# Will this change to a Trainium2 kernel pass its check?

The kernel runs 3 model parts in a row (pythia, phi, minicpm) on the 8 cores of one Trainium2 chip. It is written with Tile and Bass and kept as a source tree under src/, which a build step joins into one file. The check builds it, runs it in the instruction-level simulator with the race detector on, and compares the outputs with a reference. The source before the change passes.

## The change

~~~diff
--- a/src/minicpm/loads.py
+++ b/src/minicpm/loads.py
@@ -2,7 +2,7 @@
 from src.common.stream import Load
 from src.common.transpose import as_row, load_columns
 from src.common.weights import Sliced, model_slices
-from src.minicpm.config import BL, C, KT_F, ROW_COS, ROW_GC, ROW_SIN, WD_CUTS, WD_EARLY, WQ_CUTS
+from src.minicpm.config import C, KT_F, ROW_COS, ROW_GC, ROW_SIN, WD_CUTS, WD_EARLY, WQ_CUTS
 FLIGHT = 4
 def load_small(k):
     load_columns(k, k.gat, "g_a")
@@ -32,11 +32,7 @@
     w_kv = Load(k.wkv, (k.wkv[:], model_slices(k.ins["w_kv"], 0, 20)))
     k.stream.run("front", [w_q[0], w_uk, w_kv, *w_q[1:]])
 def load_cache(k):
-    k.lat = [*k.lat_first]
-    k.stream.run("cache", [_rot(k, 0), _latents(k, 0), _latents(k, 1), _rot(k, 1), _latents(k, 2)])
-def load_last_latents(k):
-    k.lat.append(k.lat_last)
-    k.stream.run("latents", [_latents(k, BL - 1)])
+    k.stream.run("cache", [_rot(k, 0), _latents(k, 0), _latents(k, 1), _rot(k, 1), *(_latents(k, i) for i in (2, 3))])
 def load_absorbed(k, after):
     w_uv = k.ins["w_uv"].rearrange("(p k) h e -> p (k h e)", p=P)
     w_o = k.ins["w_o"].rearrange("(j q c) n -> q j (c n)", j=4, c=5)
--- a/src/minicpm/plan.py
+++ b/src/minicpm/plan.py
@@ -13,7 +13,7 @@
     gate_up=5, squares=7, turned_hid=(0, 1, 3, 4), shares=(2, 7, 0), out=6,
 )
 IDLE = dict(
-    latents=(0, 1), queries=(4, 2), received=(2, 1), keys_2a=(6, 1), keys_2b=(4, 1),
+    latents=(0, 0), queries=(4, 1), received=(2, 1), keys_2a=(6, 1), keys_2b=(4, 1),
     keys_3a=(6, 1), tail=(3, 1), context=(2, 1), before_fetch=(5, 4), mix=(2, 8), w_o=(1, 1), x2=(0, 8),
     activation=(2, 4),
     hid=(2, 1), shares=(0, 6),
@@ -27,12 +27,11 @@
     live("phi.out", "mix", xs=[B, NL])
     live("phi.v", "query", wq=[[P, (b - a) * 480 + 32] for a, b in WQ_CUTS.cuts], gat=[P, 1, KD], wkv=[P, KD, KV])
     live("phi.v", "head", wuk=[P, 2, HL * HE], rows=[1, ROW_END])
-    live("phi.v", "keys", rot=[[P, 32, ROT]] * 2)
+    live("phi.down", "keys", rot=[[P, 32, ROT]] * 2)
     live("phi.out", "mix", wuv=[P, 2, H, HE])
     live("phi.out", "mix", wo=[P, 4, 5, NL])
     live("keys", "ffn", wg=WG_CUTS.tiles(FL, 2))
-    live("phi.v", "attention", lat_first=[[P, ST, C]] * (BL - 1))
-    live("phi.down", "attention", lat_last=[P, ST, C])
+    live("phi.down", "attention", lat=[[P, ST, C]] * BL)
     live("phi.down", "query", wukt=[HE, HL, 2, P], rope=[P, ROT], sel4=[B, BL])
     live("phi.down", "query", F32, cs=[P, 2], nsin=[P, 1], m7=[B, 2])
     live("phi.down", "keys", sel=[B, BL, 64])
--- a/src/phi/config.py
+++ b/src/phi/config.py
@@ -5,7 +5,8 @@
 NT = T // P
 ROT = 16
 GROUP = 4
-DOWN_EARLY = 8
+DOWN_EARLY = 6
 WUP_CUTS = Cuts((*((t, t + 1) for t in range(4)), *((t, t + 2) for t in range(4, KD, 2))))
 WQKV_CUTS = Cuts((t, t + 4) for t in range(0, KD, 4))
+QK_EARLY = 2
 
--- a/src/phi/loads.py
+++ b/src/phi/loads.py
@@ -2,18 +2,25 @@
 from src.common.heads import JT, bias_load, wo_loads
 from src.common.stream import Load
 from src.common.transpose import load_columns
-from src.phi.config import NT
+from src.common.weights import Sliced, model_slices
+from src.phi.config import NT, WQKV_CUTS
 def load_up(k):
     k.stream.run("phi_up", [*k.wup.loads(k.ins["w_up"]), bias_load(k)])
     load_columns(k, k.columns, "g_a", "b_a")
+def _qk(k, tiles, first):
+    weights = [k.ins["w_q"], k.ins["w_k"]]
+    cuts = WQKV_CUTS.cuts[first : first + len(tiles)]
+    return [Load(t, *((t[:, m], model_slices(w, *cut)) for m, w in enumerate(weights))) for t, cut in zip(tiles, cuts)]
+def load_qk_early(k):
+    k.stream.run("phi_qk", _qk(k, k.wqk_early, 0))
 def load_qkv(k, after):
+    k.wqk = Sliced(WQKV_CUTS, [*k.wqk_early, *k.wqk_late])
     angles = lambda name: k.ins[name][:, :].rearrange("(t p) c -> p t c", t=NT)
-    loads = k.wqk.loads(k.ins["w_q"], k.ins["w_k"])
-    loads.insert(2, Load(
+    small = Load(
         [k.cos, k.sin, k.bup], (k.cos[:], angles("cos")), (k.sin[:], angles("sin")),
         (k.bup[:], k.ins["b_up"][:].rearrange("(m j) -> m j", j=JT)),
-    ))
-    k.stream.run("phi_qkv", loads + k.wv.loads(k.ins["w_v"]), after)
+    )
+    k.stream.run("phi_qkv", [small, *_qk(k, k.wqk_late, len(k.wqk_early)), *k.wv.loads(k.ins["w_v"])], after)
 def _down(k, tiles, first):
     src = k.ins["w_down"][:, :].rearrange("(m j) n -> m j n", m=P)
     return [Load(t, (t[:], src[:, j, :])) for j, t in enumerate(tiles, first)]
--- a/src/phi/plan.py
+++ b/src/phi/plan.py
@@ -2,15 +2,15 @@
 from src.common.base import D, F32, KD, N_CORES, NL, P
 from src.common.heads import E, FL, HL, JT, NQ
 from src.common.norms import STATS
-from src.phi.config import DOWN_EARLY, GROUP, ROT, T, NT, WQKV_CUTS, WUP_CUTS
+from src.phi.config import DOWN_EARLY, GROUP, ROT, T, NT, QK_EARLY, WQKV_CUTS, WUP_CUTS
 def plan():
     live = Lives("phi")
     live.banks(spread=[3], up=[6, 7, 1, 5, 0, 4])
     live.banks(qk=[2, 6], v=[5, 0], turned_heads=[1, 4], scores=[2, 4, 6, 7], probs=[2, 6], values=[7, 2], mix=[6, 7])
     live.banks(chunk=[3, 1, 4, 5, 0, 6, 7, 6, 6])
-    live("pythia.down", "head", columns=[P, 2, KD])
-    live("pythia.down", "up", wup=WUP_CUTS.tiles(FL), bout=[P, 2, NL])
-    live("pythia.down", "v", bqkv=[P, 3, NL])
+    live("pythia.up", "head", columns=[P, 2, KD])
+    live("pythia.up", "up", wup=WUP_CUTS.tiles(FL), bout=[P, 2, NL])
+    live("pythia.up", "v", bqkv=[P, 3, NL])
     live("pythia.down", "qk", xg=[[P, KD, P + 2], [P, KD, P]])
     live("pythia.down", "up", F32, gbf=[P, KD, 2])
     live("pythia.down", "up", F32, stats=[P, N_CORES * NT * STATS])
@@ -19,7 +19,9 @@
     live("up", "qk", F32, copies=2, shifts=[P, GROUP, T])
     live("head", "up", s16=[[P, 2, NT]] * 2)
     live("head", "up", bup=[P, JT])
-    live("head", "qk", wqk=WQKV_CUTS.tiles(NQ, 2))
+    qk = [[P, 2, b - a, NQ] for a, b in WQKV_CUTS.cuts]
+    live("pythia.down", "v", wqk_early=qk[:QK_EARLY])
+    live("head", "v", wqk_late=qk[QK_EARLY:])
     live("head", "v", wv=WQKV_CUTS.tiles(NQ), cos=[P, NT, ROT], sin=[P, NT, ROT])
     live("up", "v", hT=[P, KD, T])
     live("up", "minicpm.query", wdown_first=[[P, D]] * DOWN_EARLY)
--- a/src/phi/weave.py
+++ b/src/phi/weave.py
@@ -77,8 +77,9 @@
     down_last(k, JT - 2)
 def out(k, following, prepare):
     k.part.append(k.part_last)
-    down_rest(k, 0)
+    down_rest(k, 0, 1)
+    arrival = finish_first(k, following)
     prepare()
-    down_rest(k, *range(1, CHUNKS - 1))
-    return finish_first(k, following)
+    down_rest(k, *range(2, CHUNKS - 1))
+    return arrival
 
--- a/src/pythia/down.py
+++ b/src/pythia/down.py
@@ -17,7 +17,7 @@
     )
 def down_freeing(k):
     i, acc = NT - 1, chunk_banks(k, CHUNKS)
-    features_first(k, acc, _hid(k, i), k.arena.by_claim(("pythia.wdown_first",), "phi.wqk", "phi.wv"))
+    features_first(k, acc, _hid(k, i), k.arena.by_claim(("pythia.wdown_first",), "phi.wqk_late", "phi.wv"))
     done = [*k.wdown[DOWN_FREED:], *k.wo, k.mixT, k.mixR, *k.hid[DOWN_FREED:]]
     last, owner = range(DOWN_FREED, JT), lambda rank: owns_rest(rank, i)
     chunks_last(k, "down3", acc, k.part[i], i, _hid(k, i), last, "a" * CHUNKS, owner, filled=done)
@@ -33,7 +33,7 @@
     for i in handed:
         scatter(k, f"sum{i}", k.recv[i], k.part[i])
     for i in handed:
-        sum_up(k, i, k.bsum[:], k.xres[i][:])
+        sum_up(k, i, k.bsum[:], k.xres[i][:], places=in_place(k.recv[i]))
         scale_twice(k, k.scaled[i], k.y[i], k.gain)
         k.dve.bn_stats(out=k.stats[:, i, :], in_=k.y[i][:])
         collect(k, i)
--- a/src/pythia/plan.py
+++ b/src/pythia/plan.py
@@ -39,6 +39,5 @@
     live("down", "sums", xres_first=[[P, NL]] * 2)
     live("down", "phi.down", y_handed=[[P, NL]] * 2)
     live("phi.up", "minicpm.keys", y_stored=[[P, NL]] * 2)
-    live("down", "sums", F32, four=[P, 4, NL], two=[P, 2, NL], one=[P, NL])
     return live
 
--- a/src/schedule.py
+++ b/src/schedule.py
@@ -23,9 +23,10 @@
     stage("pythia.head", pythia_head.head, pythia)
     stage("pythia.pass_two", pythia_weave.pass_two, pythia)
     stage("pythia.attend", pythia_weave.attend, pythia)
-    stage("pythia.up", pythia_up.up, pythia)
+    stage("pythia.up", phi_loads.load_up, phi)
+    pythia_up.up(pythia)
     stage("pythia.down", pythia_loads.load_residual, pythia, phi)
-    phi_loads.load_up(phi)
+    phi_loads.load_qk_early(phi)
     handed = len(phi.xg)
     pythia_down.down(pythia, range(0, 3))
     with block(pythia, pythia_down.traffic(pythia, phi), alternate=True):
@@ -44,10 +45,9 @@
         phi_weave.qk(phi)
         stage("phi.v", minicpm_loads.load_small, minicpm)
         minicpm_loads.load_front(minicpm)
-        minicpm_loads.load_cache(minicpm)
+        phi_weave.v(phi)
+        stage("phi.down", minicpm_loads.load_cache, minicpm)
         phi.stream.flush(late=True)
-        phi_weave.v(phi)
-        stage("phi.down", minicpm_loads.load_last_latents, minicpm)
         phi_weave.down(phi, lambda: minicpm_weave.begin(minicpm))
         settled = phi.exchange.settle()
         stage("phi.out", minicpm_loads.load_absorbed, minicpm, settled)
~~~

## Review

The change moves some Phi weight loads and some MiniCPM latent tiles to other stages and drops the scratch tiles four, two and one from src/pythia/plan.py. Which files and lines under src/common define the arena?

~~~text
$ grep -rnE 'def |^class ' src/common
src/common/partials.py:4:def chunk(w, c):
src/common/partials.py:6:def chunk_banks(k, count):
src/common/partials.py:8:def evacuate(k, engine, part, c, ps):
src/common/partials.py:10:def chunk_pipeline(k, name, depth, chunks, products, **done):
src/common/partials.py:19:def scatter(k, slot, recv, part):
src/common/partials.py:22:def in_place(recv):
src/common/partials.py:25:def sum_up(k, i, *terms, places=None):
src/common/transpose.py:3:def copy(k, engine, out, src):
src/common/transpose.py:5:def affine(k, engine, out, src, scale, bias):
src/common/transpose.py:10:def transposes(k, pairs, ident=None):
src/common/transpose.py:14:def by_identity(k, pairs, ident=None):
src/common/transpose.py:18:def turned_tiles(out, rows, t0):
src/common/transpose.py:24:def as_row(vector):
src/common/transpose.py:26:def load_rows(k, rows, *names):
src/common/transpose.py:30:def load_columns(k, columns, *names):
src/common/transpose.py:33:def gain_columns(k, out, rows, between=lambda: None):
src/common/transpose.py:39:def angle_columns(k, out, rows, width):
src/common/transpose.py:43:def spread_by_product(k, out, row):
src/common/handover.py:7:def landings(k, tiles):
src/common/handover.py:11:def out_rows(k, i):
src/common/handover.py:13:def hand_over(k, slot, x, y):
src/common/handover.py:16:def scale_twice(k, out, y, gain):
src/common/handover.py:21:def turn_own(k, out, rows):
src/common/handover.py:31:def hand_over_turned(k, slot, x, own):
src/common/handover.py:39:def collect(k, i):
src/common/handover.py:47:def deliver(k, slot, landing, pieces):
src/common/layer.py:6:class Program:
src/common/layer.py:7:    def __init__(self, ctx: ExitStack, tc, stages, plans):
src/common/layer.py:15:    def close(self):
src/common/layer.py:18:class Layer:
src/common/layer.py:19:    def __init__(self, program, name, ins, out):
src/common/layer.py:25:    def fresh(self, name):
src/common/layer.py:27:    def bank(self, name, shape, dtype=F32):
src/common/arena.py:9:class Spec:
src/common/arena.py:10:    def __init__(self, name, shape, dtype, born, dies, copies):
src/common/arena.py:15:class Family(list):
src/common/arena.py:16:    def __init__(self, shapes, wrap=list):
src/common/arena.py:19:class Lives:
src/common/arena.py:20:    def __init__(self, layer):
src/common/arena.py:22:    def banks(self, **turns):
(134 lines in all)
~~~

The list named src/common/partials.py lines 19 to 25 for scatter, in_place and sum_up. What does sum_up do with places left as None, and what memory does in_place hand it in exchange for the scratch tiles?

~~~text
$ cat -n src/common/partials.py | sed -n '1,60p'
1	from src.common.base import ALU, CHUNKS, CW, F32, N_CORES, P
2	from src.common.pipeline import Step, pipeline
3	from src.common.transpose import copy
4	def chunk(w, c):
5	    return w.rearrange("p (r c n) -> p c r n", r=N_CORES, c=CHUNKS)[:, c]
6	def chunk_banks(k, count):
7	    return [k.bank("chunk", [P, N_CORES, CW]) for _ in range(count)]
8	def evacuate(k, engine, part, c, ps):
9	    return copy(k, engine, part[:, :, c * CW : (c + 1) * CW], ps[:])
10	def chunk_pipeline(k, name, depth, chunks, products, **done):
11	    tiles, steps = chunk_banks(k, depth), []
12	    for n, (part, c) in enumerate(chunks):
13	        ps = tiles[n % depth]
14	        frees = [part] * all(part is not other for other, _ in chunks[n + 1 :])
15	        frees += [ps] * (n + depth >= len(chunks))
16	        empty = lambda part=part, c=c, ps=ps: evacuate(k, "a", part, c, ps)
17	        steps.append(Step(lambda n=n, ps=ps: products(n, ps[:]), [(k.act, empty)], frees))
18	    pipeline(k, name, steps, depth, **done)
19	def scatter(k, slot, recv, part):
20	    k.exchange.send(slot, (recv[:], part[:]), rearrange="R p S n -> S p R n")
21	    k.exchange.arrive(slot, recv)
22	def in_place(recv):
23	    pairs = recv[:, 4:8].rearrange("p c n -> p (c n)").bitcast(F32).rearrange("p (c n) -> p c n", c=2)
24	    return recv[:, 0:4], pairs, pairs[:, 0]
25	def sum_up(k, i, *terms, places=None):
26	    recv, (four, two, one) = k.recv[i], places or (k.four[:], k.two[:], k.one[:])
27	    add = lambda out, a, b: k.dve.tensor_tensor(out=out, in0=a, in1=b, op=ALU.add)
28	    k.exchange.arrivals_only(add(four, recv[:, 0:4], recv[:, 4:8]))
29	    add(two, four[:, 0:2], four[:, 2:4])
30	    add(one, two[:, 0], two[:, 1])
31	    for term in terms[:-1]:
32	        add(one, one, term)
33	    add(k.y[i][:], one, terms[-1])
~~~

in_place keeps the four in the receiving tile itself and the pairs as F32 over its upper half. The list also shows src/common/arena.py with Spec, Family and Lives. How does the arena place tiles, and open or release them at a stage?

~~~text
$ cat -n src/common/arena.py | sed -n '80,159p'
80	        block.place(start)
81	    return max(start + block.bytes for block, start in at.items())
82	def first_fit(blocks):
83	    placed, at = [], {}
84	    for new in blocks:
85	        lowest = 0
86	        for start, end, s in placed:
87	            if s.first <= new.last and new.first <= s.last:
88	                if lowest + new.bytes <= start:
89	                    break
90	                lowest = max(lowest, end)
91	        at[new] = lowest
92	        insort(placed, (lowest, lowest + new.bytes, new), key=lambda p: p[0])
93	    return at
94	class Arena:
95	    def __init__(self, ctx, tc, stages, plans):
96	        self.stages, self.now, self.layers = stages, -1, {}
97	        self.tiles = {name: tiles for plan in plans for name, tiles in plan.tiles.items()}
98	        self.turns = {name: turn for plan in plans for name, turn in plan.turns.items()}
99	        limit = tc.nc.sbuf_bytes_remaining // ALIGN * ALIGN
100	        height = pack([s for specs, _ in self.tiles.values() for s in specs], stages, limit)
101	        assert height <= limit, f"the plan needs {height} of {limit} bytes"
102	        self.sbuf = ctx.enter_context(tc.tile_pool(name="sbuf", bufs=1))
103	        self.psum = ctx.enter_context(tc.tile_pool(name="psum", bufs=1, space=PSUM))
104	    def serve(self, layer, name):
105	        self.layers.setdefault(name, []).append(layer)
106	    def enter(self, stage):
107	        self.now += 1
108	        assert self.stages[self.now] == stage, f"{stage} where {self.stages[self.now]} is due"
109	        for name, (specs, wrap) in self.tiles.items():
110	            plan, attribute = name.split(".")
111	            if specs[0].copies > 1:
112	                continue
113	            if specs[0].last == self.now - 1:
114	                for layer in self.layers[plan]:
115	                    delattr(layer, attribute)
116	            if specs[0].first == self.now:
117	                tile = wrap([self.place(s) for s in specs])
118	                for layer in self.layers[plan]:
119	                    setattr(layer, attribute, tile)
120	    def close(self):
121	        assert self.now == len(self.stages) - 1, f"ends in {self.stages[self.now]}"
122	    def place(self, spec):
123	        assert spec.first <= self.now <= spec.last, f"{spec.name} in {self.stages[self.now]}"
124	        at = spec.at + spec.taken % spec.copies * spec.stride
125	        spec.taken += 1
126	        return self.sbuf.tile(spec.shape, spec.dtype, name=spec.name, offset=at)
127	    def fresh(self, name):
128	        return self.place(self.tiles[name][0][0])
129	    def by_claim(self, names, *later):
130	        ours, takers = ([s for name in group for s in self.tiles[name][0]] for group in (names, later))
131	        meets = lambda a, b: a.at < b.at + b.bytes and b.at < a.at + a.bytes
132	        first = [next((n for n, t in enumerate(takers) if meets(s, t)), len(takers)) for s in ours]
133	        return sorted(range(len(first)), key=first.__getitem__)
134	    def bank(self, name, shape, dtype):
135	        turn = self.turns[name]
136	        turn.append(turn.pop(0))
137	        return self.psum.tile(shape, dtype, name=f"{name.replace('.', '_')}_b{turn[-1]}", offset=turn[-1] * BANK_BYTES)
~~~

The diff reorders src/phi/weave.py out, with finish_first ahead of prepare. What does down of Phi do before the change, and how does out begin?

~~~text
$ cat -n src/phi/weave.py | sed -n '1,80p'
1	from src.common.base import CHUNKS, P
2	from src.common.heads import JT, NQ, REST, mix_transpose, sum_biases
3	from src.common.partials import chunk_banks
4	from src.common.transpose import copy
5	from src.phi.attention import mix_values, scores, transpose_p, transpose_qk
6	from src.phi.config import NT
7	from src.phi.down import down_first, down_last, down_rest, finish_first, residual
8	from src.phi.loads import load_down, load_qkv, load_wo
9	from src.phi.norm import finish_stats, gains_as_tokens, normalize, spread_stats
10	from src.phi.qkv import angles, finish_qk, finish_v, project_qk, project_v
11	from src.phi.up import finish_up, open_up, project_up, save_up
12	def head(k, after):
13	    k.qk_acc, k.v_acc, k.s = ([None] * NT for _ in range(3))
14	    load_qkv(k, after)
15	    gains_as_tokens(k)
16	    finish_stats(k)
17	def up(k, beside):
18	    load_down(k)
19	    open_up(k)
20	    project_up(k, 0, 3)
21	    sum_biases(k)
22	    copy(k, "g", k.bupf[:], k.bup[:])
23	    angles(k)
24	    spread_stats(k)
25	    project_up(k, 3, 18)
26	    for g in range(5):
27	        normalize(k, g)
28	    beside()
29	    project_up(k, 18, 20, by_feature=True)
30	    save_up(k)
31	def qk(k):
32	    k.pool.memset(k.wo[2][REST:, :], 0.0)
33	    load_wo(k)
34	    project_qk(k, 0, 0, 1, 2, 3)
35	    project_qk(k, 1, 0)
36	    project_qk(k, 0, 4)
37	    finish_up(k, 0, 5)
38	    finish_qk(k, 0)
39	    finish_up(k, 5, 7)
40	    project_qk(k, 1, 1, 2)
41	    transpose_qk(k, 0)
42	    project_qk(k, 1, 3)
43	    scores(k, 0)
44	    project_qk(k, 1, 4)
45	def v(k):
46	    k.pool.memset(k.mix[:, :, NQ:], 0.0)
47	    k.pool.memset(k.mixR[REST:, :], 0.0)
48	    k.rest_of = lambda tt: k.mixR[:, tt * P : (tt + 1) * P]
49	    finish_qk(k, 1)
50	    project_v(k, 0, 0, 18)
51	    transpose_qk(k, 1)
52	    project_v(k, 0, 18, 20)
53	    project_v(k, 1, 0, 4)
54	    scores(k, 1)
55	    finish_v(k, 0)
56	    project_v(k, 1, 4, 20)
57	    finish_v(k, 1)
58	def down(k, beside):
59	    k.acc0, k.part = chunk_banks(k, CHUNKS), [k.part_first]
60	    transpose_p(k, 0)
61	    down_first(k, 0, 1, range(3))
62	    transpose_p(k, 1)
63	    down_first(k, 1, 2, range(3))
64	    mix_values(k, 0)
65	    down_first(k, 2, 3, range(3))
66	    mix_values(k, 1)
67	    mix_transpose(k, 0)
68	    finish_up(k, 7, 8)
69	    down_first(k, 3, 4, range(3))
70	    mix_transpose(k, 1)
71	    finish_up(k, 8, 10)
72	    residual(k)
73	    beside()
74	    down_first(k, 4, 6, range(3))
75	    down_first(k, 0, 6, range(3, 5))
76	    down_first(k, 6, JT - 2)
77	    down_last(k, JT - 2)
78	def out(k, following, prepare):
79	    k.part.append(k.part_last)
80	    down_rest(k, 0)
~~~

In the diff finish_first moves ahead of prepare and of the later down_rest parts. What do finish_first, down_rest, finish_rest and last_chunk in src/phi/down.py wait for and send?

~~~text
$ cat -n src/phi/down.py | sed -n '1,70p'
1	from src.common.base import ALU, CHUNKS, P
2	from src.common.exchange import Traffic
3	from src.common.handover import collect, hand_over, landings
4	from src.common.heads import JT, chunks_last, features_first, output_products, output_steps
5	from src.common.matmul import Woven
6	from src.common.partials import chunk_banks, chunk_pipeline, evacuate, in_place, scatter, sum_up
7	from src.common.transpose import copy
8	from src.phi.config import NT
9	def traffic(k, following):
10	    k.recv = [k.recv_first, k.recv_last]
11	    slots = ("sum0", "sum1", "x", "out0", "out1")
12	    return Traffic(slots, [*k.recv, *landings(k, range(NT)), following.x])
13	def _hid(k, tt):
14	    return lambda j: k.hid[:, j, tt * P : (tt + 1) * P]
15	def down_first(k, j0, j1, chunks=range(CHUNKS)):
16	    features_first(k, k.acc0, _hid(k, 0), range(j0, j1), chunks, opens=j0 == 0)
17	def down_last(k, j0):
18	    done = [k.hid, k.mixT, k.mixR, *k.wo, *k.wdown[j0:]]
19	    chunks_last(k, "phi_down0", k.acc0, k.part[0], 0, _hid(k, 0), range(j0, JT), "vavav", filled=done)
20	    scatter(k, "sum0", k.recv[0], k.part[0])
21	def down_rest(k, *chunks):
22	    products = lambda n, ps: output_products(k, ps, 1, chunks[n], _hid(k, 1))
23	    parts, done = [(k.part[1], c) for c in chunks], [k.hid, k.mixT, k.mixR, *k.wo, *k.wdown]
24	    chunk_pipeline(k, f"phi_down{chunks[0] + 1}", min(2, len(chunks)), parts, products, filled=done)
25	def last_chunk(k):
26	    c, bank = CHUNKS - 1, chunk_banks(k, 1)[0]
27	    steps = output_steps(k, bank[:], 1, c, _hid(k, 1))
28	    return Woven(lambda step: step(), [(step,) for step in [*steps, lambda: evacuate(k, "a", k.part[1], c, bank)]])
29	def send_rest(k):
30	    scatter(k, "sum1", k.recv[1], k.part[1])
31	    collect(k, 0)
32	def residual(k):
33	    for x, rest in zip(k.xres, (k.rest_first, k.rest_last)):
34	        k.pool.tensor_tensor(out=rest[:], in0=x[:], in1=k.bsum[:], op=ALU.add)
35	def finish_first(k, following):
36	    sum_up(k, 0, k.rest_first[:])
37	    rows = k.y[0][0 : following.x.shape[0], :]
38	    arrival = hand_over(k, "x", following.x, rows)
39	    copy(k, "v", following.xs[:], rows)
40	    return arrival
41	def finish_rest(k):
42	    k.exchange.settle()
43	    sum_up(k, 1, k.rest_last[:], places=in_place(k.recv[1]))
44	    collect(k, 1)
~~~

Hazards to weigh: two chunk tiles on one bank after the regrouped down_rest; the in_place overwrite. The chunk turn at src/phi/plan.py line 10 has nine entries, ending 6, 7, 6, 6; down_rest takes at most two banks per call. chunk_pipeline hands frees to Step and pipeline in src/common/pipeline.py. What do the lines there do with frees, filled and depth, and in which order are the tiles of the steps released?

~~~text
$ grep -rnE . src/common/pipeline.py
1:class Step:
2:    def __init__(self, fill, empty, frees=()):
3:        self.fill, self.empty, self.frees = fill, empty, list(frees)
4:def pipeline(k, name, steps, depth, filled=(), emptied=()):
5:    full, free = k.pipes
6:    done, after = {}, []
7:    count = 0
8:    for step in steps:
9:        count += len(step.empty)
10:        after.append(count)
11:        done[free, count] = step.frees
12:    done[free, count] = [*done[free, count], *emptied]
13:    done[full, len(steps)] = list(filled)
14:    with k.tc.tile_critical(name=name, done=done):
15:        for n, step in enumerate(steps):
16:            if n >= depth:
17:                k.pe.wait_ge(free, after[n - depth])
18:            step.fill().then_inc(full, 1)
19:            for engine in dict.fromkeys(engine for engine, _ in step.empty):
20:                engine.wait_ge(full, n + 1)
21:            for _, evacuate in step.empty:
22:                evacuate().then_inc(free, 1)
~~~

src/common/pipeline.py puts both chunk tiles into one tile_critical and waits for free only when n reaches depth. The Python lines do not settle how overlap is ordered. Which lines of docs/ speak of overlapping tiles, release, tile_critical or deadlock?

~~~text
$ grep -rnE 'overlap|release|tile_critical|deadlock' docs
(library or docs, not printed)
~~~

src/common/partials.py takes CHUNKS and CW from src/common/base.py. What are NL and CHUNKS, and with them the count of chunk banks taken before and after the regrouping?

~~~text
$ cat -n src/common/base.py | sed -n '1,35p'
1	from concourse import bass, mybir
2	BF16 = mybir.dt.bfloat16
3	F32 = mybir.dt.float32
4	ALU = mybir.AluOpType
5	ACT = mybir.ActivationFunctionType
6	AX = mybir.AxisListType
7	ENG = mybir.EngineType
8	PSUM = bass.MemoryType.PSUM
9	P = 128
10	D = 2560
11	KD = D // P
12	N_CORES = 8
13	NL = D // N_CORES
14	CW = 64
15	CHUNKS = NL // CW
16	BANK_BYTES = 2048
17	MASKED = -1.0e30
18	GROUPS = [list(range(N_CORES))]
19	ALL_CORES = ("core_a", "core_b", "hbm")
~~~

NL is 320, so CHUNKS is 5; the old takes of 5, 1, 2 and 1 fit the nine turns, the new 5, 2, 2 and 1 are ten and give the second pair bank 6 twice. The docs grep pointed to docs/trainium-docs/programming-models/02-tile.md lines 36 and 48. What does Tile do with two tiles on the same bytes when one is used after the other was written?

~~~text
$ cat -n docs/trainium-docs/programming-models/02-tile.md | sed -n '44,56p'
(library or docs, not printed)
~~~

By line 48 of that page, the first write to a tile placed with offset= is held back until earlier-written tiles on shared bytes have been used for the last time. Inside one tile_critical of depth 2, lines 15 to 22 of src/common/pipeline.py put no wait for free before the second fill. The docs grep named a Critical sections part of docs/trainium-docs/programming-models/02-tile.md. Do the section rules order two tiles on one bank in a section with done?

~~~text
$ cat -n docs/trainium-docs/programming-models/02-tile.md | sed -n '114,172p'
(library or docs, not printed)
~~~

The rule for offset tiles began at line 48 of docs/trainium-docs/programming-models/02-tile.md and ran on past line 56. What do the next lines say of an older tile that is used after a newer tile on the same bytes was allocated, and is that refused?

~~~text
$ cat -n docs/trainium-docs/programming-models/02-tile.md | sed -n '56,84p'
(library or docs, not printed)
~~~

By the section rules the kernel orders the instructions of a body against each other, and by line 62 of that page the compile stops with a deadlock message where a single instruction has one tile as its input and a different tile at those bytes as its output. Does anything in lib/ say that a section counts as one such instruction, or where Deadlock detected is raised?

~~~text
$ grep -rnE '[Dd]eadlock detected|active_crit_inst|class .*Critical|one scheduled instruction|same (bytes|slot|bank).*(section|critical)|section.*same (bytes|slot|bank)' lib/concourse
(library or docs, not printed)
~~~

The lib grep gave lib/concourse/mybir.pyi line 1315, where the critical section is a class derived from Instruction, and lib/concourse/tile_scheduler.py lines 131 and 145 with the Deadlock message. Weighed with the offset-tile rule, that a first write waits for the earlier tile's last use and that one instruction reading one tile and writing another on its bytes stops the compile, and with a section being an Instruction: will the build refuse the pair on bank 6?

## Verdict

1. The change regroups down_rest in src/phi/weave.py from chunks 0 and 1 to 3 into 0, 1 and 2, 3. The chunk turn at src/phi/plan.py line 10 stays 3, 1, 4, 5, 0, 6, 7, 6, 6.
2. CHUNKS is 320 / 64 = 5 (src/common/base.py). Takes before: 5 + 1 + 2 + 1 = 9; the pair got 7, 6. Takes now: 5 + 2 + 2 + 1 = 10; the first pair gets 6, 7, the second 6, 6, and last_chunk wraps to 3.
3. src/common/pipeline.py lines 14 to 22 put both steps of the second pair in one tile_critical. With depth 2 PE does not wait for free before the second fill, while ACT evacuates the first (src/common/partials.py line 16). Tile puts no waits between the instructions of a section's body.
4. The section is an Instruction; the second tile on bank 6 needs the last use of the first, which lies in the same section. This likely ends in the refusal for a deadlock. The alternative, weighed lower, is a data race between PE and ACT.
5. With the views from in_place, sum_up overwrites recv on the one engine, DVE (src/common/partials.py lines 22 to 33); its first add reads and writes recv[:, 0:4] in one instruction, and four becomes BF16. Still open: pack height with the new lives, weighed below step 4.

Forecast: deadlock.

## The check

~~~text
tile_stack_pythia_phi_minicpm_b.py: 49 modules, 2456 lines
E   concourse.bass_interp.DeadlockException: Deadlock detected!
E   Tile minicpm_wd_early_0_7880 (needed by I-9810, InstRemoteWaitInc from src/common/stream.py:15) is waiting for a slot of tag 'offset=96704 bytes=5120 bufs=1 align_bytes=32' of pool 'sbuf' (bufs=1); live tiles on the bytes of that tag's free slots: phi_recv_first_0_6962.
E   Tile phi_chunk_b6_7810 (needed by I-9787, InstRemoteWaitInc from src/common/pipeline.py:14) is waiting for a slot of tag 'offset=12288 bytes=2048 bufs=1 align_bytes=32' of pool 'psum' (bufs=1); all of that tag's slots are held by phi_chunk_b6_7809.
E   If the tiles on a line above must be live at the same time, raise bufs= for their tag or give some of them another tag.
E   If tiles on the same bytes must be live at the same time, give one of them other bytes, for example with offset= or a larger ring window.
Core 0 deadlocked waiting for tile slot minicpm_wd_early_0_7880 (space=SB, bytes=655360, tag=Some("offset=96704 bytes=5120 bufs=1 align_bytes=32_sbuf_95")) in I-9810
Core 0 deadlocked waiting for tile slot phi_chunk_b6_7810 (space=PSUM, bytes=262144, tag=Some("offset=12288 bytes=2048 bufs=1 align_bytes=32_psum_98")) in I-9787
(cores stuck: [0]; every core's waits and its program are in check.log)
1 failed
~~~

## Finding the cause

The output answers the question: the build refuses phi_chunk_b6_7810 for bank 6 held by phi_chunk_b6_7809, and names minicpm_wd_early waiting on phi_recv_first as well. What do the waits in check.log show for recv_first, and is that second wait only behind the first?

~~~text
$ grep -rnE 'recv_first|chunk_b6_78|I-9787|I-9810' check.log
3:Core 0, ins I-9788, InstRemoteWaitInc from src/common/pipeline.py:14 deadlocked waiting for instruction I-9787, InstRemoteWaitInc from src/common/pipeline.py:14 to start in instruction I-9788
19:Core 0, ins I-9804, InstNoOp from src/common/pipeline.py:14 deadlocked waiting for instruction I-9787, InstRemoteWaitInc from src/common/pipeline.py:14 to start in instruction I-9804
36:Core 0, ins I-7812, BassTileCriticalSection from src/common/pipeline.py:14 deadlocked waiting for instruction I-9787, InstRemoteWaitInc from src/common/pipeline.py:14 to start in instruction I-7812
55:Core 0, ins I-7844, InstRemoteWaitInc from src/common/pipeline.py:14 deadlocked waiting for instruction I-9787, InstRemoteWaitInc from src/common/pipeline.py:14 to complete in instruction I-7844
189:Core 0, ins I-9811, InstRemoteWaitInc from src/common/stream.py:15 deadlocked waiting for instruction I-9810, InstRemoteWaitInc from src/common/stream.py:15 to start in instruction I-9811
193:Core 0, ins I-9813, InstNoOp from src/common/stream.py:15 deadlocked waiting for instruction I-9810, InstRemoteWaitInc from src/common/stream.py:15 to start in instruction I-9813
198:Core 0, ins I-7884, BassTileCriticalSection from src/common/stream.py:15 deadlocked waiting for instruction I-9810, InstRemoteWaitInc from src/common/stream.py:15 to start in instruction I-7884
200:Core 0, ins I-7888, InstRemoteWaitInc from src/common/stream.py:15 deadlocked waiting for instruction I-9810, InstRemoteWaitInc from src/common/stream.py:15 to complete in instruction I-7888
1298:Core 0, ins I-9848, InstRemoteWaitInc from src/common/pipeline.py:14 deadlocked waiting for instruction I-9787, InstRemoteWaitInc from src/common/pipeline.py:14 to start in instruction I-9848
1375:Core 0, ins I-8320, InstRemoteWaitInc from src/common/pipeline.py:14 deadlocked waiting for instruction I-9787, InstRemoteWaitInc from src/common/pipeline.py:14 to start in instruction I-8320
2043:Core 0, ins I-8382, InstMatmult from src/common/transpose.py:12 deadlocked waiting for instruction I-9787, InstRemoteWaitInc from src/common/pipeline.py:14 to start in instruction I-8382
2047:Core 0, ins I-8383, InstMatmult from src/common/transpose.py:12 deadlocked waiting for instruction I-9787, InstRemoteWaitInc from src/common/pipeline.py:14 to start in instruction I-8383
2052:Core 0, ins I-8384, InstMatmult from src/common/transpose.py:12 deadlocked waiting for instruction I-9787, InstRemoteWaitInc from src/common/pipeline.py:14 to start in instruction I-8384
2058:Core 0, ins I-8385, InstMatmult from src/common/transpose.py:12 deadlocked waiting for instruction I-9787, InstRemoteWaitInc from src/common/pipeline.py:14 to start in instruction I-8385
2065:Core 0, ins I-8386, InstMatmult from src/common/transpose.py:12 deadlocked waiting for instruction I-9787, InstRemoteWaitInc from src/common/pipeline.py:14 to start in instruction I-8386
[cut]
~~~

The new bank turns are meant to stay clear of the banks that MiniCPM takes around the second pair and the last chunk. Which ps numbers does prepare in src/minicpm/weave.py take?

~~~text
$ cat -n src/minicpm/weave.py | sed -n '1,80p'
1	from src.common.base import BF16, KD, P
2	from src.common.matmul import warm
3	from src.minicpm.attention import (
4	    context, exponentiate, negated_max, new_context, normalize_context, rope_scores, scores, softmax_sums,
5	    spread_reciprocals, weights,
6	)
7	from src.minicpm.consts import (
8	    constants, fills, late_constants, new_latent_constants, repeat_angles, rope_constants,
9	)
10	from src.minicpm.ffn import (
11	    apply_g_m, clear_gate_slots, down, gate_up, gated_activation, hid_transposes, load_silu_table, residual,
12	    rms_of_x2, send_out, send_shares, square_x2, sum_of_squares, sum_shares,
13	)
14	from src.minicpm.keys import early_latents, latents, rot_evacuations, rot_transposes
15	from src.minicpm.latent import new_latent, new_latent_columns, new_latent_rows, new_latent_values, new_scores
16	from src.minicpm.loads import load_down, load_g_m, load_main
17	from src.minicpm.mix import apply_w_o, apply_w_uv, open_w_o, send_mix, send_x2, transpose_mix, transpose_x2
18	from src.minicpm.plan import AT, IDLE
19	from src.minicpm.queries import (
20	    absorb_w_uk, project_new_latent, project_queries, queries_to_sbuf, receive_queries, rms_of_x, rms_to_columns,
21	    send_new_latent, send_queries, transpose_w_uk, transpose_x,
22	)
23	def idle(k, where, **how):
24	    bank, count = IDLE[where]
25	    return warm(k, k.ps[bank][:], count, **how)
26	def banks(k, *numbers):
27	    k.ps |= {n: k.bank("ps", [P, 512]) for n in numbers}
28	    k.ps16 |= {n: k.ps[n][:].bitcast(BF16) for n in numbers}
29	def begin(k):
30	    repeat_angles(k)
31	    fills(k)
32	def prepare(k):
33	    banks(k, 2, 3, 4, 5, 6, 7)
34	    constants(k)
35	    k.nc.scalar.preload_act_table_set("natural_log_exp_and_others")
36	    rope_constants(k)
37	    transpose_w_uk(k)
38	    new_latent_constants(k)
39	def head(k, phi, fill):
40	    transpose_x(k)
41	    fill(2)
42	    rms_of_x(k, phi.recv_first[0 : k.x.shape[0]].rearrange("p c n -> p (c n)"))
43	def query(k, fill):
44	    project_queries(k, range(0, 10))
45	    project_new_latent(k)
46	    send_new_latent(k)
47	    project_queries(k, range(10, KD))
48	    rms_to_columns(k)
49	    queries_to_sbuf(k)
50	    fill(2)
51	    k.queries_ready = absorb_w_uk(k)
52	    send_queries(k)
53	    fill(2)
54	    rot_transposes(k, 0)
55	    fill(2)
56	    rot_evacuations(k, 0, "va")
57	    fill()
58	def keys(k):
59	    load_main(k, k.queries_ready)
60	    banks(k, 0, 1)
61	    k.kt = {}
62	    load_g_m(k)
63	    late_constants(k)
64	    early_latents(k, 0)
65	    new_latent_rows(k)
66	    idle(k, "latents")
67	    early_latents(k, 1)
68	    rot_transposes(k, 1)
69	    idle(k, "queries")
70	    new_latent(k)
71	def attention(k):
72	    k.kt[2], k.kt[3] = k.fresh("kt"), k.fresh("kt")
73	    receive_queries(k)
74	    idle(k, "received")
75	    rot_evacuations(k, 1, "aa")
76	    new_latent_values(k)
77	    rope_scores(k, 0, range(4))
78	    scores(k, 0, 0)
79	    scores(k, 0, 1)
80	    new_latent_columns(k)
~~~

The ten chunk takes of down, the changed out and last_chunk are to get ten turns in src/phi/plan.py, in the form that stands there now. How do the bank lines of the changed src/phi/plan.py read?

~~~text
$ grep -rnE live.banks src/phi/plan.py
8:    live.banks(spread=[3], up=[6, 7, 1, 5, 0, 4])
9:    live.banks(qk=[2, 6], v=[5, 0], turned_heads=[1, 4], scores=[2, 4, 6, 7], probs=[2, 6], values=[7, 2], mix=[6, 7])
10:    live.banks(chunk=[3, 1, 4, 5, 0, 6, 7, 6, 6])
~~~

The log puts section I-7812 and the matrix products behind it on I-9787; line 42 of src/minicpm/weave.py names recv_first in rms_of_x, so the second wait is likely a consequence. The MiniCPM turn gives prepare banks 1, 5, 0, 4, 2, 3, leaving 6 and 7. Does warm in src/common/matmul.py, given count 0 by the changed IDLE latents, run without fault?

~~~text
$ grep -rnE . src/common/matmul.py
1:from src.common.base import P
2:def by_hand(k, out, lhsT, rhs, start=False, stop=True):
3:    return k.pe.matmul(out, lhsT=lhsT, rhs=rhs, start=start, stop=stop, skip_group_check=True)
4:def accumulate(k, out, pairs, first=True, last=True):
5:    pairs = list(pairs)
6:    for n, (lhsT, rhs) in enumerate(pairs):
7:        ins = k.pe.matmul(out, lhsT, rhs, start=first and n == 0, stop=last and n == len(pairs) - 1)
8:    return ins
9:def warm(k, out, count, cols=512, rhs=None):
10:    rhs = k.ones[:, 0:1].to_broadcast([P, cols]) if rhs is None else rhs
11:    return [by_hand(k, out[:, 0:cols], k.ones[:], rhs, start=True) for _ in range(count)]
12:class Woven:
13:    def __init__(self, step, todo):
14:        self.step, self.todo = step, list(todo)
15:    def __call__(self, n=None):
16:        for _ in range(len(self.todo) if n is None else min(n, len(self.todo))):
17:            self.step(*self.todo.pop(0))
~~~

warm with count 0 returns an empty list, by line 11 of src/common/matmul.py, so the changed IDLE entry is harmless there. The edit gives the second pair of chunk banks two banks, 6 and 7, and leaves 6 for last_chunk, clear of the banks of prepare. Does the build now order the kernel, and does the run then pass?

The message names phi_chunk_b6_7810 waiting for bank 6, held by phi_chunk_b6_7809, at src/common/pipeline.py line 14. The change regroups out in src/phi/weave.py into down_rest(k, 0, 1) and down_rest(k, *range(2, CHUNKS - 1)), so the takes are 5, 2, 2 and 1, ten in all, from the nine turns at src/phi/plan.py line 10. The first pair gets 6 and 7, the second 6 and 6, both used in one tile_critical, whose second tile waits for a last use in the same section. The old takes 5, 1, 2 and 1 gave 6, then 7 and 6, then 6. The log shows later instructions waiting for I-9787. The wait of minicpm_wd_early for phi_recv_first is likely a consequence, since rms_of_x at src/minicpm/weave.py line 42 names recv_first.

~~~diff
--- a/src/phi/plan.py
+++ b/src/phi/plan.py
@@ -7,7 +7,7 @@
     live = Lives("phi")
     live.banks(spread=[3], up=[6, 7, 1, 5, 0, 4])
     live.banks(qk=[2, 6], v=[5, 0], turned_heads=[1, 4], scores=[2, 4, 6, 7], probs=[2, 6], values=[7, 2], mix=[6, 7])
-    live.banks(chunk=[3, 1, 4, 5, 0, 6, 7, 6, 6])
+    live.banks(chunk=[3, 1, 4, 5, 0, 6, 7, 6, 7, 6])
     live("pythia.up", "head", columns=[P, 2, KD])
     live("pythia.up", "up", wup=WUP_CUTS.tiles(FL), bout=[P, 2, NL])
     live("pythia.up", "v", bqkv=[P, 3, NL])
~~~

The build should order the second chunk pair on banks 6 and 7, and last_chunk lies on bank 6 again, apart from banks 1, 5, 0, 4, 2 and 3 of prepare. The check likely passes.

~~~text
tile_stack_pythia_phi_minicpm_b.py: 49 modules, 2456 lines
Relative error of output 0 in the simulator: 4.097e-03
Relative error of output 1 in the simulator: 5.977e-03
Relative error of output 2 in the simulator: 7.595e-03
1 passed
~~~

## Why

Phi takes 5 chunk banks in down, 2 in each down_rest call of the regrouped out and 1 in last_chunk, ten in all, but the chunk turn in src/phi/plan.py kept nine entries ending 6, 7, 6, 6. The call for chunks 2 and 3 got bank 6 twice, and src/common/pipeline.py fills both tiles in one tile_critical. Tile's scheduler stopped the build: phi_chunk_b6_7810 waited for the slot held by phi_chunk_b6_7809. With only the turn changed to end 6, 7, 6, 7, 6, the check passed. That edit also moved last_chunk from bank 3 to 6; the runs do not isolate this, but the message names the pair.

Here the build held where each down_rest call with two tiles had them on different banks, and failed where one call had both on bank 6.

Read before the verdict: src/common/partials.py:1-60, src/common/arena.py:80-159, src/phi/weave.py:1-80, src/phi/down.py:1-70, src/common/base.py:1-35, docs/trainium-docs/programming-models/02-tile.md:44-56, docs/trainium-docs/programming-models/02-tile.md:114-172, docs/trainium-docs/programming-models/02-tile.md:56-84.
